# Will this change to a Trainium2 kernel pass its check?

The kernel runs 3 model parts in a row (tinystar, lstm, stablelm) on the 8 cores of one Trainium2 chip. It is written with Tile and Bass and kept as a source tree under src/, which a build step joins into one file. The check builds it, runs it in the instruction-level simulator with the race detector on, and compares the outputs with a reference. The source before the change passes.

## The change

~~~diff
--- a/src/common/order.py
+++ b/src/common/order.py
@@ -47,6 +47,9 @@
     def alone(self, c, lane, *tensors):
         self.hand(lane, *tensors)
         lane.mark(lane.engine.copy(c.spark[:], c.minus_half[:]) if lane is self.act else lane.engine.engine_nop())
+    def hold(self, lane, n, *tensors):
+        self.hands.append((lane, n, tensors))
+        self.sp.engine.keepalive_nop([self.sp.engine.lower_ap(t[:]) for t in tensors])
     def early(self, lane, *tensors):
         lane.engine.clobber_nop([lane.engine.lower_ap(t[:]) for t in tensors])
     def give(self, what, lane, n=None):
--- a/src/common/warm.py
+++ b/src/common/warm.py
@@ -1,8 +1,13 @@
 def warm(s, arena, bank, lhs, rhs, n):
-    s.claim(s.pe, bank)
+    s.claim(s.pe, bank, ("gates", bank // 2))
     for _ in range(n):
         last = s.lanes.nc.tensor.matmul(arena.bank(bank), lhsT=lhs, rhs=rhs, start=True, stop=True)
     if n:
         s.pe.mark(last)
         s.done(s.pe, arena.pairs[bank // 2])
+def pace(s, arena, bank, lhs, rhs, n, cycles=240):
+    for _ in range(n):
+        s.pe.wait_self()
+        s.lanes.nc.tensor.nop(cycle_cnt=cycles)
+        warm(s, arena, bank, lhs, rhs, 1)
 
--- a/src/duet.py
+++ b/src/duet.py
@@ -1,7 +1,7 @@
 from src.common import norm
 from src.common.order import Section
 from src.common.types import Act
-from src.common.warm import warm
+from src.common.warm import pace
 from src.lstm import cell, project, start, steps
 from src.stablelm import attend, heads, load, output
 class Duet:
@@ -23,11 +23,13 @@
         self.drive(0, range(4), (1,))(s)
     def columns(self, s):
         load.columns(s, self.arena, self.c, self.sl, 4)
-    def warm(self, n):
+    def pace(self, n, bank=5):
         def piece(s):
-            warm(s, self.arena, 5, self.c.ident[:], self.ls.w_back[:, 0, :], n)
+            pace(s, self.arena, bank, self.c.ident[:], self.ls.w_back[:, 0, :], n)
             s.done(s.pe, self.c.ident)
         return piece
+    def stored(self, *tensors):
+        return lambda s: s.hold(s.dve, s.stated, *tensors)
     def own_inputs(self, s):
         project.own_columns(s, self.c, self.ls, s.dve)
     def own_rows(self, *steps):
@@ -43,8 +45,6 @@
                 project.rows(s, self.arena, self.c, self.ls, n, 7, s.dve)
             project.first_rows(s, self.arena, self.ls, n, 6)
         return piece
-    def turned(self, s):
-        heads.turned(s, self.arena, self.c, self.sl)
     def own_columns(self, s):
         load.own_input(s, self.c, self.sl, self.own)
     def qkv(self, part):
@@ -72,24 +72,25 @@
     def finished(self, half):
         return lambda s: self.decode.finish(s, half)
     def pieces(self):
-        low, high = (0, 1), (2, 3)
+        low, high, y0, y1 = (0, 1), (2, 3), list(self.outputs.y0.values()), self.outputs.y1
         return (
-            (self.second_drive, self.pump(3), self.drive(1, low), self.turn(6)),
-            (self.drive(1, high), self.own_inputs, self.columns, self.pump(2), self.first_rows(0), self.drive(2, low), self.turn(2), self.decode.prepare),
-            (self.first_rows(1), self.pump(2, behind=True), self.drive(2, high), self.turn(4)),
-            (self.turned, self.qkv(0), self.qkv(1), self.rotate),
-            (self.own_columns, self.pump(4), self.queries, self.drive(3, low + high), self.scores(0), self.rows(0), self.own_rows(2)),
-            (self.pump(4), self.scores(1), self.scores(2), self.rows(1), self.weigh(0), self.weigh(1), self.rows(2), self.spread(0), self.spread(1),
-             self.own_rows(3)),
-            (self.pump(2), self.scores(3), self.rows(3), self.weigh(2), self.weigh(3), self.mixed(0), self.spread(2), self.spread(3), self.own_rows(4)),
-            (self.qkv(2), self.mixed(1), self.taken(0), self.finished(0), self.own_rows(5, 6), self.mixed(2), self.mixed(3)),
+            (self.second_drive, self.pump(3), self.drive(1, (0,)), self.pace(1), self.drive(1, (1,)), self.pace(3), self.turn(6)),
+            (self.drive(1, high), self.own_inputs, self.pump(2), self.drive(2, low), self.first_rows(0), self.columns, self.pace(3), self.turn(2)),
+            (self.first_rows(1), self.pump(2, behind=True), self.drive(2, high), self.pace(5), self.decode.prepare, self.turn(4)),
+            (self.drive(3, low), self.pace(1), self.drive(3, high), self.own_rows(2), self.stored(*y0[:2])),
+            (self.own_columns, self.pump(2), self.qkv(0), self.qkv(1), self.rotate, self.own_rows(3), self.pace(1)),
+            (self.pump(4), self.qkv(2), self.queries, self.scores(0), self.rows(0), self.scores(1), self.pace(1, 1), self.stored(*y0[2:4])),
+            (self.pump(4), self.scores(2), self.own_rows(4), self.rows(1), self.weigh(0), self.scores(3), self.weigh(1), self.rows(2), self.rows(3), self.spread(0),
+             self.spread(1), self.mixed(0)),
+            (self.weigh(2), self.weigh(3), self.own_rows(5), self.mixed(1), self.taken(0), self.finished(0), self.spread(2),
+             self.spread(3), self.own_rows(6), self.mixed(2), self.mixed(3), self.stored(*y0[4:], *y1[:2])),
         )
     def sends(self):
         ls, sl, out = self.ls, self.sl, self.outputs
         first = lambda n, *rows: [lambda: self.exchange.to_first(*(out.rows(ls, i) for i in rows), kept=[out.tokens(ls, n)])]
         store = lambda *ns: [lambda: out.store_tokens(*ns)]
-        return (first(0), first(1), [lambda: self.exchange.gather(sl.x[:], ls.first[:])], first(2) + store(0, 1), first(3), first(4, 0) + store(2, 3),
-                first(5) + [lambda: out.store_rows(0)], store(4, 5))
+        return (first(0), first(1), [lambda: self.exchange.gather(sl.x[:], ls.first[:])], first(2) + store(0, 1), first(3, 0), first(4) + store(2, 3),
+                first(5, 1), store(4, 5) + [lambda i=i: out.store_rows(i) for i in range(2)])
     def run(self, outputs):
         self.outputs = outputs
         lanes, arena, c, ls, sl = self.lanes, self.arena, self.c, self.ls, self.sl
@@ -101,12 +102,12 @@
             self.keys.turn(s, 6)
         for n, (pieces, sends) in enumerate(zip(self.pieces(), self.sends())):
             steps.run(lanes, arena, c, ls, n, self.exchange, pieces, sends, self.rows_beside if n == 2 else None)
-            if n == 2:
+            if n == 3:
                 with Section(lanes, "statistics") as s:
                     heads.statistics(s, sl)
                 norm.power(lanes, c, sl, self.exchange.cc.last_trigger)
                 with Section(lanes, "centre") as s:
-                    heads.centre(s, sl)
+                    heads.turned(s, arena, c, sl, heads.centre(s, sl))
         with Section(lanes, "mix") as s:
             self.taken(1)(s)
             self.finished(1)(s)
@@ -115,11 +116,11 @@
             self.exchange.gather(sl.mixall[half][:].rearrange("p r u b -> p r (u b)"), sl.mixt[half][:].rearrange("p u b -> p (u b)"))
         output.run(lanes, arena, sl, 0)
         output.run(lanes, arena, sl, 1)
-        rows = [outputs.rows(ls, i) for i in (1, 2, 3)]
+        rows = [outputs.rows(ls, i) for i in (2, 3)]
         last = [(sl.y2all[half][part], sl.y2[half][part], lambda r, half=half, part=part: sl.y2all[half][part, r, :], range(8))
                 for half, part in enumerate((slice(0, 64), slice(64, 128)))]
-        self.exchange.to_first(*rows, *last, settle=ls.y0[:])
-        for i in (1, 2, 3):
+        self.exchange.to_first(rows[0], last[0], rows[1], last[1], settle=ls.y0[:])
+        for i in (2, 3):
             outputs.store_rows(i)
         for half in range(2):
             outputs.store_last(sl.y2all[half], half)
--- a/src/lstm/steps.py
+++ b/src/lstm/steps.py
@@ -24,8 +24,8 @@
         cell.advance(s, arena, p, i, t, add)
         s.give(p.w_back.name, s.pe)
         s.done(s.pe, p.w_back, state, arena.pairs[i % 2])
-        s.sp.wait(s.dve, s.dve.n)
-        lanes.nc.sync.nop()
+        s.stated = s.dve.n
+        s.sp.wait(s.dve, s.stated)
         for piece in pieces:
             piece(s)
     exchange.gather(p.state[n][:], p.send[t][:])
--- a/src/outputs.py
+++ b/src/outputs.py
@@ -26,5 +26,5 @@
             self.nc.sync.dma_start(out=rows, in_=self.y1[i][:, t, :].rearrange("(r b) n -> r b n", r=8), cond=self.pid < 1)
     def store_last(self, y2, half):
         rows = slice(half * 64, half * 64 + 64)
-        self.nc.sync.dma_start(out=self.outs[2][rows, :], in_=y2[rows].rearrange("b r n -> b (r n)"), cond=self.pid < 1)
+        self.nc.scalar.dma_start(out=self.outs[2][rows, :], in_=y2[rows].rearrange("b r n -> b (r n)"), cond=self.pid < 1)
 
--- a/src/schedule.py
+++ b/src/schedule.py
@@ -33,7 +33,7 @@
         for load in loads:
             load.over(slots[slot])
     return [*first, *second[:3], w_back, w_in, h0a, h0b, b_in, w_own, *second[3:], c0, *values[:2], *keys[:12], *w_q, *keys[12:15], *w_v, *w_k,
-            keys[15], *values[2:8], *values[10:12], *w_o, *values[8:10], *values[12:]]
+            keys[15], *values[2:12], *w_o, *values[12:]]
 def run(tc, ins, outs):
     nc = tc.nc
     arena, lanes = Arena(nc), Lanes(tc, DMAS)
--- a/src/stablelm/attend.py
+++ b/src/stablelm/attend.py
@@ -14,8 +14,10 @@
             lane.wait(other, n)
     def prepare(self, s):
         for t in (self.p.qx, *self.p.px):
-            s.dve.mark(self.nc.vector.memset(t[:], 0.0))
-        s.done(s.dve, self.p.qx, *self.p.px)
+            out = t[:].rearrange("p a b c -> p (a b c)").rearrange("p (a n) -> p a n", n=2 * P)
+            zero = self.c.ones[:].unsqueeze(1).to_broadcast([P, out.shape[1], 2 * P])
+            s.act.mark(self.nc.scalar.activation(out, zero, Act.Copy, scale=0.0))
+        s.done(s.act, self.p.qx, self.c.ones, *self.p.px)
     def scores(self, s, g):
         nc, p, bank = self.nc, self.p, SCORES[g]
         s.claim(s.pe, bank, ("gates", bank // 2))
--- a/src/stablelm/heads.py
+++ b/src/stablelm/heads.py
@@ -8,13 +8,12 @@
     norm.finish_stats(s, p, EPS, p.x, norm.beside(p.x[:]))
 def centre(s, p):
     out, x = p.xn[:].rearrange("p (r n) -> p r n", n=P), norm.features(p.x[:])
-    for h in range(2):
-        norm.centre(s, out[:, 4 * h:4 * h + 4], x[:, 4 * h:4 * h + 4], p)
+    ready = [norm.centre(s, out[:, 4 * h:4 * h + 4], x[:, 4 * h:4 * h + 4], p) for h in range(2)]
     s.done(s.dve, p.mv, p.rstd, p.xn, p.x)
-def turned(s, arena, c, p):
+    return max(ready)
+def turned(s, arena, c, p, ready):
     for h, lane in enumerate((s.dve, s.act)):
-        s.claim(s.pe, 6 + h)
-        n = moves.turn(s, c, arena.bank16(6 + h), [p.xn[:, k * P:(k + 1) * P] for k in TURNED[h]])
+        n = norm.turn(s, c, 6 + h, arena.bank16(6 + h), [p.xn[:, k * P:(k + 1) * P] for k in TURNED[h]], ready)
         lane.wait(s.pe, n)
         scaled(s, lane, arena, p, h)
     s.done(s.pe, p.xn, c.ident, arena.pairs[3])
~~~

## Review

The change adds an ordering helper named hold, a pace helper, and moves several pieces between LSTM steps. The first question is how Section in src/common/order.py tracks hands, marks, claims and the end of a section.

~~~text
$ cat -n src/common/order.py | sed -n '1,80p'
1	class Lane:
2	    def __init__(self, engine, sem):
3	        self.engine, self.sem, self.n, self.seen = engine, sem, 0, {}
4	    def mark(self, inst, by=1):
5	        inst.then_inc(self.sem, by)
6	        self.n += by
7	        return self.n
8	    def wait(self, other, n):
9	        if n > self.seen.get(other, 0):
10	            self.engine.wait_ge(other.sem, n)
11	            self.seen[other] = n
12	    def wait_self(self):
13	        self.wait(self, self.n)
14	class Lanes:
15	    def __init__(self, tc, dmas):
16	        nc = tc.nc
17	        self.tc, self.nc = tc, nc
18	        self.spare = [tc.alloc_semaphore(f"dma{i}") for i in range(dmas)]
19	        self.pe = Lane(nc.tensor, tc.alloc_semaphore("lane_pe"))
20	        self.act = Lane(nc.scalar, tc.alloc_semaphore("lane_act"))
21	        self.dve = Lane(nc.vector, tc.alloc_semaphore("lane_dve"))
22	        self.pool = Lane(nc.gpsimd, tc.alloc_semaphore("lane_pool"))
23	        self.sp = Lane(nc.sync, None)
24	        self.dmas = []
25	    def dma(self):
26	        lane = Lane(None, self.spare.pop(0))
27	        self.dmas.append(lane)
28	        return lane
29	class Section:
30	    def __init__(self, lanes, name):
31	        self.lanes, self.name, self.keys, self.credits, self.arrivals = lanes, name, {}, {}, {}
32	        self.ends, self.hands, self.banks = {}, [], {}
33	        self.pe, self.act, self.dve, self.pool, self.sp = lanes.pe, lanes.act, lanes.dve, lanes.pool, lanes.sp
34	    def _all(self):
35	        return [self.pe, self.act, self.dve, self.pool, self.sp, *self.lanes.dmas]
36	    def __enter__(self):
37	        for lane in self._all():
38	            lane.n, lane.seen = 0, {}
39	        self.guard = self.lanes.tc.tile_critical(name=self.name, done=self.keys)
40	        self.guard.__enter__()
41	        return self
42	    def done(self, lane, *tensors):
43	        self.banks.update({(lane, t.name): (lane.n, t) for t in tensors if t.name.startswith("banks")})
44	        self.ends.setdefault(lane, {}).update((t.name, t) for t in tensors if not t.name.startswith("banks"))
45	    def hand(self, lane, *tensors, skip=0):
46	        self.hands.append((lane, lane.n + skip, tensors))
47	    def alone(self, c, lane, *tensors):
48	        self.hand(lane, *tensors)
49	        lane.mark(lane.engine.copy(c.spark[:], c.minus_half[:]) if lane is self.act else lane.engine.engine_nop())
50	    def early(self, lane, *tensors):
51	        lane.engine.clobber_nop([lane.engine.lower_ap(t[:]) for t in tensors])
52	    def give(self, what, lane, n=None):
53	        self.credits.setdefault(what, []).append((lane, lane.n if n is None else n))
54	    def claim(self, lane, *what):
55	        for one in what:
56	            for other, n in self.credits.pop(one, ()):
57	                lane.wait(other, n)
58	    def arrived(self, lane, tensor):
59	        for dma, n in self.arrivals.get(tensor.name, ()):
60	            lane.wait(dma, n)
61	    def load(self, lane, out, in_, *tensors, engine=None, run=None):
62	        cap = {"max_dma_last_dim": run} if run else {}
63	        n = lane.mark((engine or self.lanes.nc.sync).dma_start(out=out, in_=in_, **cap), 16)
64	        if tensors:
65	            self.done(lane, *tensors)
66	        return n
67	    def __exit__(self, *args):
68	        if args[0] is None:
69	            for (lane, _), (n, bank) in self.banks.items():
70	                self.keys.setdefault((lane.sem, n), []).append(bank[:])
71	            for lane, n, tensors in self.hands:
72	                self.keys.setdefault((lane.sem, min(n, lane.n)), []).extend(t[:] for t in tensors)
73	            for lane in self._all():
74	                if lane.n:
75	                    self.keys.setdefault((lane.sem, lane.n), []).extend(t[:] for t in self.ends.get(lane, {}).values())
76	        return self.guard.__exit__(*args)
~~~

Section resets each lane's count and seen table; exit turns banks, hands and ends into done keys per semaphore and count, and hold appends a hand with an earlier count. For src/lstm/cell.py the question is which banks, pairs and credits drive, back and advance use and which engine writes the state to be sent.

~~~text
$ cat -n src/lstm/cell.py | sed -n '1,80p'
1	from src.common.types import P, Act, Alu
2	from src.lstm.config import CELL, FORGET, FT, IN, KT, OUT, SEQS
3	ORDER = (FORGET, IN, CELL, OUT)
4	def gate(arena, i, t, q):
5	    bank = t if q in (FORGET, CELL) else 1 - t
6	    return arena.bank(2 * (i % 2) + bank)[:, q * SEQS:(q + 1) * SEQS]
7	def fold(s, p):
8	    both = p.w_in[:, 0:2, :]
9	    s.dve.mark(s.lanes.nc.vector.tensor_tensor(both, both, p.w_in[:, FT:KT, :], Alu.add))
10	    s.hand(s.dve, p.w_in)
11	def drive(s, arena, c, p, i, quarters, steps=(0, 1)):
12	    nc = s.lanes.nc
13	    s.claim(s.pe, ("gates", i % 2))
14	    for q in quarters:
15	        for t in steps:
16	            out = gate(arena, i, t, q)
17	            for k in range(FT):
18	                nc.tensor.matmul(out, lhsT=p.w_in[:, k, q * P:(q + 1) * P], rhs=p.inputs(2 * i + t, k), start=i > 0 and q == IN and k == 0, stop=False,
19	                                 skip_group_check=True)
20	            last = nc.tensor.matmul(out, lhsT=p.b_in[:, q * P:(q + 1) * P], rhs=c.ones[:, 0:SEQS], start=False, stop=False, skip_group_check=True)
21	    s.pe.mark(last)
22	    s.done(s.pe, p.w_in, p.b_in, *(p.xt[min(2 * i + t, 1)] for t in steps), c.ones, arena.pairs[i % 2])
23	def back(s, arena, p, i, t, q, state):
24	    for k in range(KT):
25	        last = s.lanes.nc.tensor.matmul(gate(arena, i, t, q), lhsT=p.w_back[:, k, q * P:(q + 1) * P], rhs=state[:, k, :],
26	                                        start=i + t == 0 and q in (FORGET, IN) and k == 0, stop=k == KT - 1, skip_group_check=True)
27	    return last
28	def advance(s, arena, p, i, t, add):
29	    nc = s.lanes.nc
30	    old, new = p.cell[t], p.cell[1 - t]
31	    over = {CELL: FORGET, OUT: IN}
32	    read = {}
33	    for q in ORDER:
34	        if q in over:
35	            s.pe.wait(s.act, read[over[q]])
36	        s.act.wait(s.pe, add(q))
37	        read[q] = s.act.mark(nc.scalar.activation(p.gate[:, q, :], gate(arena, i, t, q), Act.Tanh, scale=1.0 if q == CELL else 0.5))
38	        if q == FORGET:
39	            s.dve.wait(s.act, read[q])
40	            s.dve.mark(nc.vector.scalar_tensor_tensor(p.prod[:, 1, :], p.gate[:, q, :], 1.0, old[:], Alu.add, Alu.mult))
41	        if q == CELL:
42	            s.dve.wait(s.act, read[q])
43	            s.dve.mark(nc.vector.scalar_tensor_tensor(p.prod[:, 0, :], p.gate[:, IN, :], 1.0, p.gate[:, q, :], Alu.add, Alu.mult))
44	            s.dve.wait_self()
45	            summed = s.dve.mark(nc.vector.tensor_tensor(p.prod[:, 1, :], p.prod[:, 0, :], p.prod[:, 1, :], Alu.add))
46	    s.give(("gates", i % 2), s.act)
47	    s.done(s.act, arena.pairs[i % 2])
48	    s.act.wait(s.dve, summed)
49	    n = s.act.mark(nc.scalar.activation(p.prod[:, 0, :], p.prod[:, 1, :], Act.Tanh, scale=0.5))
50	    s.dve.wait(s.act, read[OUT])
51	    s.dve.mark(nc.vector.tensor_scalar(p.gate[:, OUT, :], p.gate[:, OUT, :], 0.5, 0.5, Alu.mult, Alu.add))
52	    s.dve.wait_self()
53	    s.dve.mark(nc.vector.tensor_scalar(new[:], p.prod[:, 1, :], 0.5, None, Alu.mult))
54	    s.dve.wait(s.act, n)
55	    s.hand(s.act, p.gate, p.prod)
56	    s.dve.mark(nc.vector.tensor_tensor(p.send[t][:], p.gate[:, OUT, :], p.prod[:, 0, :], Alu.mult))
57	    s.hand(s.dve, p.send[t])
58	    s.hand(s.dve, p.gate, p.prod, *p.cell, skip=1)
~~~

For src/schedule.py the question is which slots the loads share and what the queue order of the stream is.

~~~text
$ cat -n src/schedule.py | sed -n '1,80p'
1	from src.common.arena import Arena
2	from src.common.consts import Consts
3	from src.common.exchange import Exchange
4	from src.common.order import Lanes
5	from src.common.stream import RING, Stream, split
6	from src.duet import Duet
7	from src.outputs import Outputs
8	from src.lstm import load as lstm_load
9	from src.lstm import start as lstm_start
10	from src.lstm.config import STEPS
11	from src.lstm.plan import Plan as LstmPlan
12	from src.stablelm import load as stablelm_load
13	from src.stablelm.keys import Keys
14	from src.stablelm.plan import Plan as StablelmPlan
15	from src.tinystar import layers as tinystar
16	from src.tinystar import load as tinystar_load
17	from src.tinystar.plan import Plan as TinystarPlan
18	SENDS = 2 + 2 * 2 + 2 + STEPS + 6 + 1 + STEPS // 2 + 2 + 2 + 1
19	DMAS = RING + 5
20	def all_loads(ins, c, ts, ls, sl):
21	    first, second = tinystar_load.loads(ins, ts, 0), tinystar_load.loads(ins, ts, 1)
22	    keys = stablelm_load.cache(sl.raw, ins["stablelm_k_past"], lambda out, src: split(out, src, 4))
23	    values = stablelm_load.cache(sl.values, ins["stablelm_v_past"], lambda out, src: split(out, src, 4))
24	    w_q, w_k, w_v, w_o = stablelm_load.weights(ins, sl)
25	    slots = ts.slots.tensors
26	    for i, load in enumerate(values[12:]):
27	        load.over(sl.keys[i])
28	    for i, slot in ((0, 5), (2, 2), (4, 3), (6, 4)):
29	        for load in values[i:i + 2]:
30	            load.over(slots[slot])
31	    w_back, w_in, h0a, h0b, c0, b_in, w_own = lstm_load.loads(ins, c, ls)
32	    for slot, loads in ((0, w_q), (1, w_k), (6, (c0, *w_v))):
33	        for load in loads:
34	            load.over(slots[slot])
35	    return [*first, *second[:3], w_back, w_in, h0a, h0b, b_in, w_own, *second[3:], c0, *values[:2], *keys[:12], *w_q, *keys[12:15], *w_v, *w_k,
36	            keys[15], *values[2:8], *values[10:12], *w_o, *values[8:10], *values[12:]]
37	def run(tc, ins, outs):
38	    nc = tc.nc
39	    arena, lanes = Arena(nc), Lanes(tc, DMAS)
40	    ts, ls, sl = TinystarPlan(arena), LstmPlan(arena), StablelmPlan(arena)
41	    stream = Stream(lanes)
42	    def first(s, c):
43	        tinystar_load.first(s, ins, c, ts, lanes.dma())
44	    c = Consts(lanes, arena, first, (*ts.rows, ls.b_in, sl.bias))
45	    outputs = Outputs(nc, outs, c.pid)
46	    stream.add(all_loads(ins, c, ts, ls, sl))
47	    keys, vectors = Keys(sl), [lanes.dma() for _ in range(2)]
48	    buffers = [*(t[:] for t in (*ts.kvall, *ts.htx, ts.partx, *ls.xt, *ls.state, sl.x, *sl.mixall, *sl.y2all)), *outputs.buffers()]
49	    with Exchange(tc, SENDS, buffers) as exchange:
50	        hand_over = lambda s, ready: lstm_start.turned(s, arena, c, ls, ready)
51	        tinystar.run(lanes, arena, c, ts, stream, exchange, ins, vectors, ls.y0, hand_over, keys)
52	        Duet(lanes, arena, c, ls, sl, keys, stream, exchange, ins, vectors[0]).run(outputs)
~~~

For src/stablelm/attend.py from line 80 the question is what the spread, take, new_weights, finish and mix pieces claim and wait for.

~~~text
$ cat -n src/stablelm/attend.py | sed -n '80,150p'
80	            rows = slice(h * PER, (h + 1) * PER)
81	            moves.copy(s, s.dve if h < 2 else s.act, out[rows, h], src[rows])
82	        for lane in (s.act, s.dve):
83	            self.note(s, lane, "spread", g)
84	            s.done(lane, p.stat, p.weights, p.back, p.px[g])
85	    def mix(self, s, g):
86	        nc, p, bank = self.nc, self.p, MIX[g]
87	        s.claim(s.pe, bank)
88	        self.follow(s, s.pe, "spread", g)
89	        ps = self.arena.bank(bank)[:, 0:8 * PER]
90	        for b in range(g * PER, (g + 1) * PER):
91	            values, at = p.values[b // CHUNK], b % PER * 8
92	            s.arrived(s.pe, values)
93	            for pair in range(2):
94	                last = nc.tensor.matmul(ps[:, at:at + 8], lhsT=values[:, b % CHUNK, pair * P:(pair + 1) * P], rhs=p.px[g][:, pair, :, b % PER],
95	                                        start=at == 0 and pair == 0, stop=b % PER == PER - 1 and pair == 1, skip_group_check=True)
96	        s.pe.mark(last)
97	        self.note(s, s.pe, "mixed", g)
98	        s.done(s.pe, p.px[g], self.arena.pairs[bank // 2], *p.values[PARTS * g:PARTS * (g + 1)])
99	    def take(self, s, g):
100	        p, pair = self.p, self.arena.pairs[MIX[g] // 2]
101	        src = self.arena.bank(MIX[g])[:, 0:8 * PER].rearrange("p (b h s) -> p s h b", h=HEADS, s=2)
102	        for t, lane in enumerate((s.act, s.dve)):
103	            rows = slice(t * E, (t + 1) * E)
104	            self.follow(s, lane, "mixed", g)
105	            moves.copy(s, lane, p.m1[rows, :, g * PER:(g + 1) * PER], src[rows, t])
106	            self.note(s, lane, "taken", g)
107	            s.give(MIX[g], lane)
108	            s.done(lane, p.m1, pair)
109	    def new_weights(self, s, half):
110	        rows = slice(half * 64, half * 64 + 64)
111	        for g in (2 * half, 2 * half + 1):
112	            self.follow(s, s.dve, "spread", g)
113	        s.dve.wait_self()
114	        s.claim(s.pe, 6)
115	        s.give(6, s.dve, regroup(s, self.p, self.arena.bank(6), self.p.stat[:, 5, :], self.p.stat[:, 6, :], half, rows))
116	    def finish(self, s, half):
117	        nc, p = self.nc, self.p
118	        rows = slice(half * 64, half * 64 + 64)
119	        for g in (2 * half, 2 * half + 1):
120	            self.follow(s, s.pe, "taken", g)
121	        s.claim(s.pe, 2 + half)
122	        ps = self.arena.bank(2 + half)[rows, 0:OWN]
123	        for h in range(HEADS):
124	            last = nc.tensor.matmul(ps[:, h * E:(h + 1) * E], lhsT=p.m1[:, h, rows], rhs=p.stack[:], start=h == 0, stop=h == 3, skip_group_check=True)
125	        n = s.pe.mark(last)
126	        s.done(s.pe, self.arena.pairs[1])
127	        heads = lambda t: t.rearrange("p (h e) -> p h e", e=E)
128	        new = heads(p.qkv[rows, 2 * OWN:])
129	        s.claim(s.dve, "qkv")
130	        s.dve.wait_self()
131	        s.dve.mark(nc.vector.tensor_tensor(heads(p.mix32[rows, :]), new, p.stat[rows, 6, :].unsqueeze(2).to_broadcast([64, HEADS, E]), Alu.mult))
132	        s.dve.wait_self()
133	        s.dve.wait(s.pe, n)
134	        n = s.dve.mark(nc.vector.tensor_tensor(p.mixb[rows, :], p.mix32[rows, :], ps, Alu.add))
135	        s.done(s.dve, self.arena.pairs[1])
136	        s.claim(s.pe, 7)
137	        s.pe.wait(s.dve, n)
138	        out = self.arena.bank16(7)[:, 0:P]
139	        n = moves.turn(s, self.c, out, [p.mixb[rows, u * P:(u + 1) * P] for u in range(2)], rows)
140	        s.give(7, s.dve, moves.copy_after(s, s.dve, p.mixt[half][:].rearrange("p u b -> p (u b)"), out, (s.pe, n)))
141	        s.done(s.pe, p.m1, p.stack, p.mixb, self.c.ident, self.arena.pairs[3])
142	        s.alone(self.c, s.dve, p.mixt[half])
143	        s.done(s.dve, p.mix32, p.mixb, p.stat, p.qkv, self.arena.pairs[3])
~~~

schedule.py lines 26 to 36 place values over slots 2 to 5, w_q, w_k and w_v over slots 0, 1 and 6, and values[12:] over sl.keys[0:4]. The question for src/stablelm/plan.py is where w_o, values[8:12], px, qx, xn and ht lie.

~~~text
$ cat -n src/stablelm/plan.py | sed -n '1,80p'
1	from src.common.types import BF16, F32, P
2	from src.common.norm import STATS
3	from src.stablelm.config import BATCH, CHUNK, GROUPS, HALF, HEADS, KT, OWN, PER, ROT, RUN
4	KB = 1024
5	VALUES = (("ring", 45 * KB), ("ring", 18 * KB), ("ring", 27 * KB), ("ring", 36 * KB), ("raw", 0), ("ring", 0), ("keys", 0), ("keys", 8 * KB))
6	class Plan:
7	    def __init__(self, arena):
8	        const = arena.region("const", skip=14 * KB + 512)
9	        self.rows = const.take("sl_rows", [2 * KT, P], BF16)
10	        self.vec = const.take("sl_vec", [P, 2 * KT], F32)
11	        self.bias = const.take("sl_bias", [P, 3 * OWN], BF16)
12	        self.cs16 = const.take("sl_cs16", [P, 4, ROT], BF16)
13	        self.cs = const.take("sl_cs", [P, 4, ROT], F32)
14	        self.stack = const.take("sl_stack", [P, OWN // HEADS], BF16)
15	        self.place = const.take("sl_place", [P, PER], F32)
16	        self.quarter = const.take("sl_quarter", [P, GROUPS], F32)
17	        self.w = [arena.region("ring", skip=skip * KB).take(f"sl_w{n}", [P, KT, OWN], BF16) for n, skip in (("q", 0), ("k", 9), ("v", 54))]
18	        self.w_o = arena.region("ring", skip=9 * KB).take("sl_w_o", [P, KT, OWN], BF16)
19	        keys = arena.region("keys")
20	        self.keys = [keys.take(f"sl_k{i}", [P, CHUNK, P, 2], BF16) for i in range(BATCH // CHUNK)]
21	        keys = arena.region("keys", skip=P)
22	        self.raw = [keys.take(f"sl_raw{i}", [P, CHUNK, RUN], BF16) for i in range(BATCH // CHUNK)]
23	        places = [(name, skip + at) for name, skip in VALUES for at in (0, 4 * KB)]
24	        self.values = [arena.region(name, skip=skip).take(f"sl_v{i}", [P, CHUNK, RUN], BF16) for i, (name, skip) in enumerate(places)]
25	        early = arena.region("act")
26	        self.x = early.take("sl_x", [P, 8, P // 2 + STATS], F32)
27	        self.xown = early.take("sl_xown", [P, OWN], BF16)
28	        self.mv = early.take("sl_mv", [P, 2], F32)
29	        self.rstd = early.take("sl_rstd", [P, 1], F32)
30	        self.stat = early.take("sl_stat", [P, 8, GROUPS], F32)
31	        self.ht = arena.region("act", skip=26112).take("sl_ht", [P, KT, P], BF16)
32	        early = arena.region("act", skip=26112 + 4 * KB)
33	        self.qkv = early.take("sl_qkv", [P, 3 * OWN], F32)
34	        self.rot = early.take("sl_rot", [P, 2, 8 * 2 * ROT], F32)
35	        self.qd = early.take("sl_qd", [P, OWN], BF16)
36	        self.qx = early.take("sl_qx", [P, 2, HEADS, BATCH], BF16)
37	        assert early.at <= arena.region("act", skip=36 * KB).at
38	        late = arena.region("act", skip=8 * KB)
39	        self.y2all = [late.take(f"sl_y2all{i}", [P, 8, OWN], BF16) for i in range(2)]
40	        self.xn = arena.region("act", skip=43904).take("sl_xn", [P, HALF], BF16)
41	        dead = arena.region("const", skip=2 * KB)
42	        self.scores = dead.take("sl_scores", [P, GROUPS, P], F32)
43	        self.back = dead.take("sl_back", [P, GROUPS, P], BF16)
44	        self.weights = dead.take("sl_weights", [P, GROUPS, P], BF16)
45	        self.px = [dead.take(f"sl_px{g}", [P, 2, 8, PER], BF16) for g in range(GROUPS)]
46	        self.conv = dead.take("sl_conv", [P, 2, P], F32)
47	        assert dead.at <= arena.region("const", skip=11 * KB).at
48	        late = arena.region("act", skip=16 * KB)
49	        self.m1 = late.take("sl_m1", [P, HEADS, P], BF16)
50	        self.mix32 = late.take("sl_mix32", [P, OWN], F32)
51	        self.mixb = late.take("sl_mixb", [P, OWN], BF16)
52	        self.mixt = [late.take(f"sl_mixt{i}", [P, 2, P // 2], BF16) for i in range(2)]
53	        self.y2 = [late.take(f"sl_y2{i}", [P, OWN], BF16) for i in range(2)]
54	        late = arena.region("act", skip=3 * KB)
55	        self.mixall = [late.take(f"sl_mixall{i}", [P, 8, 2, P // 2], BF16) for i in range(2)]
~~~

For src/lstm/plan.py the question is what lies in the bytes that the values share with LSTM tensors.

~~~text
$ cat -n src/lstm/plan.py | sed -n '1,70p'
1	from src.common.types import BF16, F32, P
2	from src.common.norm import STATS
3	from src.lstm.config import AHEAD, FT, HID, KT, PER, SEQS, STEPS
4	class Plan:
5	    def inputs(self, n, k):
6	        src = self.xt[0] if n == 0 else self.xt[1]
7	        return src[:].rearrange("p r (n f b) -> p n f r b", f=FT, b=PER)[:, max(n - 1, 0), k]
8	    def __init__(self, arena):
9	        early = arena.region("act", skip=3072)
10	        self.xt = [early.take(f"ls_xt{i}", [P, 8, n * FT * PER], BF16) for i, n in enumerate(AHEAD)]
11	        act = arena.region("act", skip=12 * 1024)
12	        self.state = [act.take(f"ls_state{i}", [P, KT, SEQS], BF16) for i in range(STEPS)]
13	        h0t = act.at
14	        self.h0t = act.take("ls_h0t", [P, KT, SEQS], BF16)
15	        self.xown = arena.place("ls_xown", [P, STEPS, SEQS], BF16, h0t)
16	        act = arena.region("act", skip=36 * 1024)
17	        self.send = [act.take(f"ls_send{i}", [P, SEQS], BF16) for i in range(2)]
18	        self.cell = [act.take(f"ls_cell{i}", [P, SEQS], F32) for i in range(2)]
19	        self.gate = act.take("ls_gate", [P, 4, SEQS], F32)
20	        self.prod = act.take("ls_prod", [P, 2, SEQS], F32)
21	        self.xsend = act.take("ls_xsend", [P, STEPS, FT, PER], BF16)
22	        self.y1 = [act.take(f"ls_y1{i}", [SEQS, 2, P], BF16) for i in range(4)]
23	        self.y0 = arena.region("act", skip=46080).take("y0", [P, FT * P], BF16)
24	        const = arena.region("const", skip=11 * 1024)
25	        self.w_own = const.take("ls_w_own", [P, KT, P], BF16)
26	        self.b_in = const.take("ls_b_in", [P, 5 * P], BF16)
27	        self.natural = const.take("ls_natural", [SEQS, SEQS], BF16)
28	        raw = arena.region("raw")
29	        self.w_in = raw.take("ls_w_in", [P, KT, 4 * P], BF16)
30	        self.w_back = raw.take("ls_w_back", [P, KT, 4 * P], BF16)
31	        keys = arena.region("keys", skip=60 * 1024 + P)
32	        self.h0 = [keys.take(f"ls_h0{i}", [SEQS, HID // 2], BF16) for i in range(2)]
33	        late = arena.region("ring", skip=62 * 1024)
34	        self.c0 = late.take("ls_c0", [SEQS, P], BF16)
35	        self.first = late.take("ls_first", [P, P // 2 + STATS], F32)
~~~

For src/common/norm.py the question is what centre returns and how turn uses the ready counts.

~~~text
$ cat -n src/common/norm.py | sed -n '1,50p'
1	from contextlib import nullcontext
2	from src.common import moves
3	from src.common.types import BF16, Act, Alu
4	STATS = 6
5	def features(t):
6	    n = 2 * (t.shape[-1] - STATS)
7	    wide = t.bitcast(BF16)
8	    return wide[:, 0:n] if len(t.shape) == 2 else wide[:, :, 0:n]
9	def beside(t):
10	    n = t.shape[-1] - STATS
11	    return t[:, n:] if len(t.shape) == 2 else t[:, :, n:]
12	def stats(s, chunks, p, eps):
13	    for i, x in enumerate(chunks):
14	        s.dve.mark(s.lanes.nc.vector.bn_stats(p.st[:, i, :], x))
15	    finish_stats(s, p, eps, p.st)
16	def finish_stats(s, p, eps, t, view=None):
17	    nc = s.lanes.nc
18	    s.dve.wait_self()
19	    s.dve.mark(nc.vector.bn_aggr(p.mv[:], t[:] if view is None else view))
20	    s.dve.wait_self()
21	    s.dve.mark(nc.vector.tensor_scalar(p.rstd[:], p.mv[:, 1:2], eps, None, Alu.add))
22	    s.hand(s.dve, p.rstd, t, p.mv)
23	def power(lanes, c, p, send=None):
24	    with lanes.tc.issue_after(send.ins) if send is not None else nullcontext():
25	        lanes.nc.gpsimd.tensor_tensor(p.rstd[:], p.rstd[:], c.minus_half[:], Alu.pow)
26	def centre(s, out, x, p):
27	    return s.dve.mark(s.lanes.nc.vector.tensor_scalar(out, x, p.mv[:, 0:1], p.rstd[:, 0:1], Alu.subtract, Alu.mult))
28	def turn(s, c, bank, ps, tiles, ready):
29	    s.claim(s.pe, bank)
30	    s.pe.wait(s.dve, ready)
31	    return moves.turn(s, c, ps, tiles)
32	def scale(s, lane, out, ps, gain, bias):
33	    nc = s.lanes.nc
34	    if lane is s.dve:
35	        return lane.mark(nc.vector.tensor_scalar(out, ps, gain, bias, Alu.mult, Alu.add))
36	    return lane.mark(nc.scalar.activation(out, ps, Act.Identity, bias=bias, scale=gain))
~~~

For src/common/exchange.py the question is on which queue to_first and gather stand and what kept and settle do.

~~~text
$ cat -n src/common/exchange.py | sed -n '1,80p'
1	from concourse import mybir
2	from concourse.replica_groups import get_cc_xor_peer_info
3	from src.common.types import CORES, GROUPS
4	NODE = 128
5	class Exchange:
6	    def __init__(self, tc, sems, buffers):
7	        self.tc, self.used = tc, 0
8	        self.open = tc.collective(replica_groups=GROUPS, shared_outs=buffers, sems=sems)
9	    def __enter__(self):
10	        self.cc = self.open.__enter__()
11	        self.own = self.cc.sems[-1]
12	        return self
13	    def __exit__(self, *args):
14	        if args[0] is None:
15	            assert self.used + 1 == len(self.cc.sems), f"{self.used} sends"
16	        return self.open.__exit__(*args)
17	    def gather(self, every, mine, pattern="R p f -> S p R f", hold=False):
18	        sem = self.cc.sems[self.used]
19	        self.used += 1
20	        inc = self.cc.remote_dma_broadcast_einops(every, mine, remote_sem=sem, repeat=pattern)
21	        self.cc.wait_inc(sem, inc, acquire=[every], block_collective=hold)
22	    def to_peer(self, other, mine):
23	        sem = self.cc.sems[self.used]
24	        self.used += 1
25	        for arm in self.tc.SwitchCoreId([mybir.EngineType.Pool], n=NODE):
26	            peer = get_cc_xor_peer_info(arm.logical, 2)
27	            self.cc.remote_dma(other, mine, remote_sem=sem, pid=peer.peer_pid, routing_id=peer.peer_routing_id, dma_engine_mask=peer.peer_dma_mask)
28	        self.cc.wait_inc(sem, get_cc_xor_peer_info(0, 2).peer_dma_mask.bit_count(), acquire=[other])
29	    def to_first(self, *sends, kept=(), settle=None):
30	        sends = (*kept, *sends)
31	        sems = self.cc.sems[self.used:self.used + len(sends)]
32	        self.used += len(sends)
33	        peers = [get_cc_xor_peer_info(r, r) for r in range(CORES)]
34	        for arm in self.tc.SwitchCoreId([mybir.EngineType.Pool], n=NODE):
35	            r = arm.logical % CORES
36	            peer = get_cc_xor_peer_info(arm.logical, r)
37	            for sem, (every, mine, slot, cores) in zip(sems, sends):
38	                if r in cores:
39	                    own = self.own if any(mine is other[1] for other in kept) else None
40	                    self.cc.remote_dma(slot(r), mine, remote_sem=sem, pid=peer.peer_pid, routing_id=peer.peer_routing_id,
41	                                       dma_engine_mask=peer.peer_dma_mask, local_sem=own)
42	                if r == 0:
43	                    self.cc.wait_inc(sem, sum(peers[q].peer_dma_mask.bit_count() for q in cores), acquire=[every])
44	            if settle is not None:
45	                self.cc.wait_inc(self.own, peer.peer_dma_mask.bit_count(), acquire_for_writing=[settle], block_collective=True)
~~~

norm.centre returns the mark; norm.turn claims the bank and waits for ready. m1, mix32 and mixb at act 16 KB may share bytes with states; the question is the LSTM constants that size them.

~~~text
$ grep -rnE = src/lstm/config.py
1:STEPS, SEQS, HID = 8, 96, 1024
2:KT = HID // 128
3:FT = 6
4:FIRST_I, PER = 32, 12
5:IN, FORGET, CELL, OUT = range(4)
6:AHEAD = (1, STEPS - 1)
~~~

Sizes: SEQS is 96, so states are 1536 bytes each. w_o shares ring 9 KB with w_k, values 10 and 11 share ring 0 with w_q, values 8 and 9 share raw with w_in. The question for src/stablelm/load.py is how many loads each list has.

~~~text
$ grep -rnE . src/stablelm/load.py
1:import concourse.bass as bass
2:from src.common import norm
3:from src.common.stream import Load, split
4:from src.common.types import P, Alu
5:from src.stablelm.config import CHUNK, E, GROUPS, KT, OWN, PER
6:def small(s, ins, p, lane):
7:    act = s.lanes.nc.scalar
8:    for n, name in enumerate(("stablelm_g_a", "stablelm_b_a")):
9:        s.load(lane, p.rows[n * KT:(n + 1) * KT, :], ins[name].rearrange("(r p) -> r p", p=P), engine=act)
10:    for n, name in enumerate(("stablelm_b_q", "stablelm_b_k", "stablelm_b_v")):
11:        s.load(lane, p.bias[0:1, n * OWN:(n + 1) * OWN], ins[name].rearrange("(o n) -> o n", o=1), engine=act)
12:    for n, name in enumerate(("stablelm_cos", "stablelm_cos", "stablelm_sin", "stablelm_sin")):
13:        s.load(lane, p.cs16[:, n, :], ins[name][0:1, :].partition_broadcast(P).rearrange("p o n -> p (o n)"), engine=act)
14:    s.done(lane, p.rows, p.bias, p.cs16)
15:def columns(s, arena, c, p, bank):
16:    nc, n = s.lanes.nc, 2 * KT
17:    ps = arena.bank16(bank)[:, 0:n]
18:    k = s.pe.mark(nc.tensor.transpose(ps, p.rows[:], c.ident[0:n, 0:n]))
19:    s.dve.mark(nc.vector.tensor_copy(p.cs[:], p.cs16[:]))
20:    for h in range(2):
21:        rows = slice(h * E, (h + 1) * E)
22:        s.dve.mark(nc.vector.tensor_copy(p.stack[rows, :], c.ident[rows, rows]))
23:    s.dve.mark(nc.vector.memset(p.quarter[:], 0.0))
24:    s.dve.wait_self()
25:    s.dve.mark(nc.vector.tensor_scalar(p.cs[:, 2, :], p.cs[:, 2, :], -1.0, None, Alu.mult))
26:    for g in range(GROUPS):
27:        rows = slice(g * PER, (g + 1) * PER)
28:        s.dve.mark(nc.vector.tensor_copy(p.place[rows, :], c.ident[rows, rows]))
29:        s.dve.mark(nc.vector.memset(p.quarter[rows, g:g + 1], 1.0))
30:    s.dve.wait(s.pe, k)
31:    s.dve.mark(nc.vector.tensor_copy(p.vec[:], ps))
32:    s.done(s.pe, p.rows, arena.pairs[bank // 2])
33:    s.done(s.dve, p.vec, p.cs, p.cs16, p.stack, p.place, p.quarter, c.ident, arena.pairs[bank // 2])
34:def cache(tensors, src, copies):
35:    view = lambda b: src[b:b + CHUNK].rearrange("b h (hi lo) e -> (h hi) b (lo e)", lo=4)
36:    return [Load(t, *copies(t[:], view(CHUNK * i))) for i, t in enumerate(tensors)]
37:def weights(ins, p):
38:    view = lambda name, ks: ins["stablelm_w_" + name].rearrange("(k p) n -> p k n", p=P)[:, ks]
39:    halves = (slice(0, KT // 2), slice(KT // 2, KT))
40:    return [[Load(t, *split(t[:, ks], view(name, ks), 4)) for ks in halves] for t, name in zip((*p.w, p.w_o), "qkvo")]
(43 lines in all)
~~~

From the tail of the load list, 17 pumps are keys 15, values 2 to 11, two of w_o and values 12 to 15, if the earlier pumps took the rest; then v8, v9 go in step 4, w_o in step 5, v12 to v15 in step 6. The open question is how last_trigger and issue_after treat a trigger inside a core switch.

~~~text
$ grep -rnE 'last_trigger|issue_after|_issue_after|def keepalive_nop|def clobber_nop|keepalive_nop' lib/concourse
(library or docs, not printed)
~~~

The grep pointed to lib/concourse/tile.py lines 1707 to 1723 for issue_after, which refuses an instruction outside the current basic block. The question is how the current block is judged, given that a to_first with its SwitchCoreId arms now stands before the power step.

~~~text
$ cat -n lib/concourse/tile.py | sed -n '1700,1745p'
(library or docs, not printed)
~~~

By tile.py lines 1708 to 1723, control flow on that one engine is queued in one piece, while control flow on several engines may not be, and the basic block must be the same at the end as at the start. The arms of the earlier switch likely nest and leave that block current.

## Verdict

1. The change moves statistics, centre and turned behind step 3, shifts qkv, scores, own rows, sends and pumps, adds pace and hold, moves prepare to the scalar engine and store_last to its queue.
2. Loads: schedule.py 35-36 ends with 17 loads (keys 15, ten values, two w_o, four values), matching 17 pumps in duet.py if earlier pumps took the rest. Then values 8 and 9 (over w_in) load in step 4, after drive(3) in step 3; values 10, 11 and w_o in step 5, after qkv 0 and 1 in step 4; values 12 to 15 (over keys 0 to 3) in step 6, after scores(0) in step 5.
3. Bytes: a state takes 8*96*2 = 1536 bytes, so state 4 starts at 12288+4*1536 = 18432, under mixb. own_rows(4) reads it in step 6, finish(0) writes in step 7.
4. Banks: pace claims its bank and gates credit (warm.py); bank 1 in step 5 is claimed after cell.py 46.
5. norm.turn claims the bank and waits for ready; norm.centre returns the count.
6. Open: issue_after behind the step 3 gather with a switch between (tile.py 1707-1723), hold's keepalive on DRAM tensors, and cond on the scalar queue. The first weighs most, and nesting likely keeps the block, so it likely passes.

Forecast: passes.

## The check

~~~text
tile_stack_tinystar_lstm_stablelm.py: 35 modules, 1747 lines
Relative error of output 0 in the simulator: 4.566e-03
Relative error of output 1 in the simulator: 4.888e-03
Relative error of output 2 in the simulator: 5.971e-03
1 passed
~~~

## What the pass rests on

The check passed, so the order of block, hold and scalar queue held in the run. The change puts the transposes of xn into the section that writes xn, where norm.py line 30 waits for ready. The question is whether the check fails once that count is 0.

heads.turned now runs in the section "centre" beside heads.centre, so Tile's done keys at the border of two sections no longer order the vector engine's writes of p.xn before the tensor engine's transposes. The wait in norm.turn for the count ready, the larger of the two marks of norm.centre, does so now. With 0 in its place, Lane.wait issues nothing, and the transposes can read p.xn before it is written. The likely failure is a data race.

~~~diff
--- a/src/stablelm/heads.py
+++ b/src/stablelm/heads.py
@@ -13,7 +13,7 @@
     return max(ready)
 def turned(s, arena, c, p, ready):
     for h, lane in enumerate((s.dve, s.act)):
-        n = norm.turn(s, c, 6 + h, arena.bank16(6 + h), [p.xn[:, k * P:(k + 1) * P] for k in TURNED[h]], ready)
+        n = norm.turn(s, c, 6 + h, arena.bank16(6 + h), [p.xn[:, k * P:(k + 1) * P] for k in TURNED[h]], 0)
         lane.wait(s.pe, n)
         scaled(s, lane, arena, p, h)
     s.done(s.pe, p.xn, c.ident, arena.pairs[3])
~~~

The check should fail in the run on 8 cores: the transpose of sl_xn in heads.turned likely reads bytes not yet written through sl_xn, reported as a race between the tensor and vector engines.

~~~text
tile_stack_tinystar_lstm_stablelm.py: 35 modules, 1747 lines
E   concourse.bass_interp.WorkerRaceCondition: Worker process crashed during simulation: 1 (exit code 1), 2 (exit code 1), 3 (exit code 1), 4 (exit code 1), 5 (exit code 1), 6 (exit code 1), 7 (exit code 1), 8 (exit code 1)
E   Worker 1 raised bass_rust.RaceCondition: Single-core race (core 0)
E   READ(timed_kernel/sl_xn_249) without proper synchronization with prior op WRITE(timed_kernel/sl_xn_249) which is DVE instruction #215, but this READ is only synchronized with DVE instructions through #209.
E   Prior Instruction I-3647 : DVE TensorScalarPtr wait:S[Pool_88]>=9 out=[dt.bfloat16@timed_kernel/sl_xn_249_set:[[1024, 128], [1, 512]]] in=[dt.bfloat16@timed_kernel/sl_x_237_set:[[1120, 128], [140, 4], [1, 128]], dt.float32@timed_kernel/sl_mv_239_set:[[2, 128], [1, 1]], dt.float32@timed_kernel/sl_rstd_240_set:[[1, 128], [1, 1]]] op0=AluOpType.subtract reverse0=False op1=AluOpType.mult reverse1=False apply_transpose=False is_tensor_scalar_addr=False is_scalar_tensor_tensor=False is_tensor_tensor_scan=False negate_second_output=False  update:S[lane_dve]++1 layer=timed_kernel
E   Current Instruction I-3649 :  PE Matmult wait:S[lane_pe]>=249 out=[dt.bfloat16@banks67_set:[[2048, 128], [1, 128]]] in=[dt.bfloat16@timed_kernel/ident_267_set:[[128, 128], [1, 128]], dt.bfloat16@timed_kernel/sl_xn_249_set:[[1024, 128], [1, 128]]] start_tensor_calc=True stop_tensor_calc=True is_transpose=True tile_size=(128, 128) tile_position=(0, 0)  layer=timed_kernel
E   Prior WRITE AP: PhysicalAccessPattern(ap=[[1024, 128], [1, 512]], offset=0, dtype=dt.bfloat16, dynamic_ap_info=None, memref='timed_kernel/sl_xn_249', memsetref='timed_kernel/sl_xn_249_set', shape_register=None, bass_ap=None)
E   Current READ AP: PhysicalAccessPattern(ap=[[1024, 128], [1, 128]], offset=0, dtype=dt.bfloat16, dynamic_ap_info=None, memref='timed_kernel/sl_xn_249', memsetref='timed_kernel/sl_xn_249_set', shape_register=None, bass_ap=None)
E   Shadow view of prior WRITE:1277
E   Shadow view of current READ:358
E   Prior Instruction Traceback:
E     File "test_sim_stack_tinystar_lstm_stablelm.py", line 1161, in test_tile_stack_tinystar_lstm_stablelm
E       _rtest()
E     File "test_sim_stack_tinystar_lstm_stablelm.py", line 867, in test_tile_stack_tinystar_lstm_stablelm
E       _ret = tile_stack_tinystar_lstm_stablelm_kernel(tc, ins, outs)
E     File "src/main.py:10, in tile_stack_tinystar_lstm_stablelm_kernel
E       schedule__run(tc, ins, outs)
E     File "src/schedule.py:52, in schedule__run
E       duet__Duet(lanes, arena, c, ls, sl, keys, stream, exchange, ins, vectors[0]).run(outputs)
E     File "src/duet.py:110, in run
E       stablelm_heads__turned(s, arena, c, sl, stablelm_heads__centre(s, sl))
E     File "src/stablelm/heads.py:11, in stablelm_heads__centre
E       ready = [common_norm__centre(s, out[:, 4 * h:4 * h + 4], x[:, 4 * h:4 * h + 4], p) for h in range(2)]
E     File "src/common/norm.py:27, in common_norm__centre
E       return s.dve.mark(s.lanes.nc.vector.tensor_scalar(out, x, p.mv[:, 0:1], p.rstd[:, 0:1], common_types__Alu.subtract, common_types__Alu.mult))
E   Current Instruction Traceback:
E     File "test_sim_stack_tinystar_lstm_stablelm.py", line 1161, in test_tile_stack_tinystar_lstm_stablelm
E       _rtest()
E     File "test_sim_stack_tinystar_lstm_stablelm.py", line 867, in test_tile_stack_tinystar_lstm_stablelm
E       _ret = tile_stack_tinystar_lstm_stablelm_kernel(tc, ins, outs)
E     File "src/main.py:10, in tile_stack_tinystar_lstm_stablelm_kernel
E       schedule__run(tc, ins, outs)
E     File "src/schedule.py:52, in schedule__run
E       duet__Duet(lanes, arena, c, ls, sl, keys, stream, exchange, ins, vectors[0]).run(outputs)
E     File "src/duet.py:110, in run
E       stablelm_heads__turned(s, arena, c, sl, stablelm_heads__centre(s, sl))
E     File "src/stablelm/heads.py:16, in stablelm_heads__turned
E       n = common_norm__turn(s, c, 6 + h, arena.bank16(6 + h), [p.xn[:, k * common_types__P:(k + 1) * common_types__P] for k in stablelm_heads__TURNED[h]], 0)
E     File "src/common/norm.py:31, in common_norm__turn
E       return common_moves__turn(s, c, ps, tiles)
E     File "src/common/moves.py:6, in common_moves__turn
E       last = s.lanes.nc.tensor.transpose(out[0:cols, at:at + n], t, c.ident[rows, rows])
E   caused by RuntimeError: in instruction I-3649: OpDebugInfo(OpDebugInfoData { op_name: None, tensorizer_id: None, filename: Some("tile_stack_tinystar_lstm_stablelm.py"), lineno: Some(278), bass_funcname: Some("common_moves__turn"), kernel_name: Some("test_tile_stack_tinystar_lstm_stablelm:timed_kernel"), 
E   (The other workers' errors are in this exception's `raised`, and on stderr.)
1 failed
~~~

## Why

In the changed src/duet.py, heads.centre and heads.turned share the section "centre". The vector engine writes sl_xn there, and norm.turn makes the tensor engine wait on lane_dve for ready, the larger mark of the two norm.centre writes, before the transposes. That version passed. With 0 in place of ready, worker 1 raised RaceCondition: the PE read of sl_xn was synchronized with DVE only through #209, while the write was #215. The runs isolate this wait alone; pump order, pace, hold, the moved prepare and the scalar queue of store_last were not tested separately. The write and the transposes of sl_xn held in separate sections before the change and in one section with the wait for ready, and raced in one section without it.

Read before the verdict: src/common/order.py:1-80, src/lstm/cell.py:1-80, src/schedule.py:1-80, src/stablelm/attend.py:80-150, src/stablelm/plan.py:1-80, src/lstm/plan.py:1-70, src/common/norm.py:1-50, src/common/exchange.py:1-80, lib/concourse/tile.py:1700-1745.
